# Will this change to a Trainium2 kernel pass its check?

The kernel runs 3 model parts in a row (internlm, longf, tinymoe) on the 8 cores of one Trainium2 chip. It is written with Tile and Bass and kept as a source tree under src/, which a build step joins into one file. The check builds it, runs it in the instruction-level simulator with the race detector on, and compares the outputs with a reference. The source before the change passes.

## The change

~~~diff
--- a/src/common/exchange.py
+++ b/src/common/exchange.py
@@ -13,6 +13,18 @@
         sem = self.handle.sems[self.used]
         self.used += 1
         return sem, first.send(self.tc, self.handle, sem, pairs), wholes
+    def probe(self, landing, src):
+        sems = self.handle.sems[self.used : self.used + 7]
+        self.used += 7
+        gain = 0
+        for rank, arm in first.arms(self.tc, first.ENGINE.Pool):
+            if rank == 0:
+                self.handle.wait_entry_barrier(synchronizes=[landing])
+                continue
+            to, mask = first.route(arm)
+            self.handle.remote_dma(landing, src, remote_sem=sems[rank - 1], pid=to.pnc, routing_id=to.rid, dma_engine_mask=mask)
+            gain = mask.bit_count()
+        return [(sem, gain, [landing]) for sem in sems]
     def collect(self, received, store, *queues):
         first.collect(self.tc, self.handle, received, store, *queues)
     def gather(self, out, src, pattern, **sizes):
--- a/src/internlm/output.py
+++ b/src/internlm/output.py
@@ -21,6 +21,8 @@
     for columns, engine in zip(NEAR, ("act", "dve")):
         share(k, k.parts, plan, i, columns, part[:, columns], engine)
     rows.scatter(link, plan.near_parts[i][:], part[:])
+    if i == 1:
+        plan.probed = link.probe(plan.probe_at[:], part[:, 0:16])
 def near_sum(k, link, plan, i):
     for columns, engine in zip(NEAR, ("act", "dve")):
         sums(k, k.flips, plan, [i], columns, [plan.near_parts[i][:, columns]], plan.y_rows[i][:, columns], engine)
--- a/src/internlm/plan.py
+++ b/src/internlm/plan.py
@@ -22,6 +22,7 @@
         self.y_rows = {i: s.take("y_rows", [ROWS, READ], BF16, "attn1-ffn2") for i in tiles if i}
         self.x_rows = s.take("x_rows", [OWN, WIDTH], BF16, "load-crit2")
         self.first_xT = a.sbuf("first_xT", [P, STEPS, P], BF16, s.at, "attn1-attn2")
+        self.probe_at = a.sbuf("probe_at", [P, 16], BF16, D + 7680, "load-crit2")
         self.y_far = s.take("y_far", [OWN, FAR], BF16, "crit2-moe")
         self.y_first = s.take("y_first", [ROWS, READ], BF16, "crit2-moe")
         self.far = k.nc.dram_tensor("far", [CORES, OWN, FAR], BF16)
--- a/src/schedule.py
+++ b/src/schedule.py
@@ -44,8 +44,8 @@
         self.load(loads1.first_loads(self.k, self.one))
         self.core, self.pool_core = self.k.nc.sync.partition_id(), self.k.nc.gpsimd.partition_id()
         one, two = self.one, self.two
-        arrivals = (*one.near_parts.values(), *one.y_near.values(), *one.far_parts, two.near_mix_all, two.near_parts, two.near_out_rows)
-        self.connect([t[:] for t in arrivals], len(arrivals), spare=LATER_SENDS)
+        arrivals = (*one.near_parts.values(), *one.y_near.values(), *one.far_parts, two.near_mix_all, two.near_parts, two.near_out_rows, one.probe_at)
+        self.connect([t[:] for t in arrivals], len(arrivals) + 6, spare=LATER_SENDS)
     def internlm(self):
         k, p = self.k, self.one
         def kv(i, c):
@@ -86,6 +86,7 @@
     def longf(self):
         k, p = self.k, self.two
         def last_links():
+            self.link.collect(self.one.probed, lambda: None)
             arrivals = (p.mix_all, p.midT_all, *p.parts, self.three.parts, self.three.y_all)
             self.connect([*(t[:] for t in arrivals), self.one.far[:, :, :], self.one.first[:, :, :]], 8, "last")
         group = attention2.near_group()
~~~

## Review

The diff adds probe to src/common/exchange.py, which slices seven semaphores, sends from Pool through first.arms and first.route, and returns waits for collect. This look asks how the class sets handle.sems and used, and what scatter and collect do around that hunk.

~~~text
$ cat -n src/common/exchange.py | sed -n '1,60p'
1	from contextlib import contextmanager
2	from src.common import first
3	from src.common.types import CHIP
4	class Exchange:
5	    def __init__(self, tc, handle, spare):
6	        self.tc, self.handle, self.used = tc, handle, spare
7	    def _send(self, out, src, **pattern):
8	        sem = self.handle.sems[self.used]
9	        self.used += 1
10	        got = self.handle.remote_dma_broadcast_einops(out, src, remote_sem=sem, **pattern)
11	        self.handle.wait_inc(sem, got, acquire=[out])
12	    def to_first(self, wholes, pairs):
13	        sem = self.handle.sems[self.used]
14	        self.used += 1
15	        return sem, first.send(self.tc, self.handle, sem, pairs), wholes
16	    def collect(self, received, store, *queues):
17	        first.collect(self.tc, self.handle, received, store, *queues)
18	    def gather(self, out, src, pattern, **sizes):
19	        self._send(out, src, repeat=pattern, sizes=sizes)
20	    def scatter(self, out, src, pattern, **sizes):
21	        self._send(out, src, rearrange=pattern, sizes=sizes)
22	@contextmanager
23	def exchange(tc, outs, sends, stream=None, spare=0):
24	    with tc.collective(replica_groups=CHIP, shared_outs=outs, sems=sends + spare, stream=stream) as handle:
25	        yield Exchange(tc, handle, spare)
~~~

The class takes semaphores from index spare upward, one per send, out of sends + spare; the waits of collect and the routes lie in src/common/first.py, named by its import. This look asks how arms, route, send and collect there choose ranks, masks, counts and the waiting engine.

~~~text
$ cat -n src/common/first.py | sed -n '1,70p'
1	from concourse.replica_groups import PhysicalAddress, get_dma_mask_from_physical, logical_to_physical_core_id
2	from src.common.types import CORES, ENGINE
3	NODE = 128
4	def arms(tc, *engines):
5	    for arm in tc.SwitchCoreId(list(engines), n=NODE):
6	        yield arm.logical % CORES, arm
7	def route(arm):
8	    phys = int(logical_to_physical_core_id(arm.logical - arm.logical % CORES, arm.node_id_4))
9	    return PhysicalAddress.from_phys(phys, node_id=arm.node_id_4), get_dma_mask_from_physical(arm.pa.phys, phys)
10	def send(tc, handle, sem, pairs):
11	    gains = 0
12	    for rank, arm in arms(tc, ENGINE.Pool):
13	        if rank == 0:
14	            handle.wait_entry_barrier(synchronizes=[landing(0) for landing, _ in pairs])
15	            continue
16	        first, mask = route(arm)
17	        for landing, src in pairs:
18	            handle.remote_dma(landing(rank), src, remote_sem=sem, pid=first.pnc, routing_id=first.rid, dma_engine_mask=mask)
19	        gains += mask.bit_count() * len(pairs) if arm.logical < CORES else 0
20	    return gains
21	def on_first(tc, store):
22	    for rank, _ in arms(tc, ENGINE.SP):
23	        if rank == 0:
24	            store()
25	def collect(tc, handle, received, store, *queues):
26	    for rank, _ in arms(tc, ENGINE.Pool, *queues):
27	        if rank == 0:
28	            for sem, gain, landings in received:
29	                handle.wait_inc(sem, gain, acquire=landings)
30	            store()
~~~

Lines 10 to 20 of src/common/first.py give each rank its own landing and sum mask.bit_count() * len(pairs) for logical cores below CORES; probe gives seven ranks one landing and keeps the last mask's count. Hazards: overlapping remote writes, a wrong gain, a shared address, a blocked Pool. This look, from get_dma_mask_from_physical, asks where the mask size is set.

~~~text
$ grep -rnE 'def get_dma_mask_from_physical|def remote_dma\b|def wait_inc|def wait_entry_barrier|def remote_dma\(|class .*[Rr]ace|def _?check.*race|race_detect' lib/concourse
(library or docs, not printed)
~~~

The hits name race_detector.pyi, timeline_sim.py and bass_interp.py but did not show where the mask size is set. This look, from the import at line 1 of src/common/first.py, asks where get_dma_mask_from_physical lives and which lines describe its engines.

~~~text
$ grep -rnE 'dma_mask_from_physical|def .*dma_mask|def get_dma_engine|_MASK\b|def logical_to_physical_core_id|bit_count' lib/concourse/replica_groups.py
(library or docs, not printed)
~~~

In lib/concourse/replica_groups.py lines 18, 563, 579 and 608 import and use the function; no size appears there. This look, following the same name, asks where it is defined and documented, with the helper names around it, over all of lib/concourse.

~~~text
$ grep -rnE 'def get_dma_mask_from_physical|def get_dma_engine_mask|def .*dma_mask.*\(|dma_engine_mask.*(bits|count|engines)|same.*landing|dma_engine_mask\.bit_count' lib/concourse
(library or docs, not printed)
~~~

The grep pointed to lib/concourse/libnrt.py lines 690 to 702 for get_dma_mask_from_physical. This look reads around them: does the number of mask bits depend on which pair of cores sends, so that the last arm's count, which probe keeps, can differ from each sender's?

~~~text
$ cat -n lib/concourse/libnrt.py | sed -n '635,712p'
(library or docs, not printed)
~~~

Lines 690 to 694 of lib/concourse/libnrt.py show that the mask is computed from the rid and se_id of both ends, so the count may vary by pair; the docstring there places the routing rule in Rust, on Fabric. The earlier grep pointed to lines 60 and 69 of lib/concourse/comms_sim_rust.pyi. What bit counts does that stub state for same and different engines?

~~~text
$ cat -n lib/concourse/comms_sim_rust.pyi | sed -n '30,85p'
(library or docs, not printed)
~~~

Lines 60 to 62 of lib/concourse/comms_sim_rust.pyi give a signature without a bit count, so that question is open; the signature takes the rid and se of both ends. From dma_engine_mask and remote_dma in the hunk, this look asks what docs/ says of mask sizes, of remote write order and of writes by several senders to one place.

~~~text
$ grep -rnE 'remote_dma|engine_mask|engine mask|remote write|two writes|same bytes|write-write|shared_outs' docs
(library or docs, not printed)
~~~

The docs lines did not show mask sizes or how writes by several senders are judged. The earlier grep pointed to lib/concourse/race_detector.pyi from line 41 to 112. What accesses does the detector compare there, and do two unordered writes count?

~~~text
$ cat -n lib/concourse/race_detector.pyi | sed -n '38,117p'
(library or docs, not printed)
~~~

The stub shows a sender clock carried to the receiving core, but, outside PSUM, not how two unordered writes are judged, so the overlapping landing stays open. The plan hunk places probe_at at D + 7680 from load to crit2. Which tiles of src/internlm/plan.py lie there in those phases, and how are near_parts, far_parts and first_xT placed?

~~~text
$ cat -n src/internlm/plan.py | sed -n '1,70p'
1	from src.common.arena import A, B, C, D, Ring
2	from src.common.memory import GATHERED, WORK, WORK_END, X_OWN, Y_ALL
3	from src.common.types import BF16, CORES, F32, P
4	from src.internlm.config import ANGLE_PARTS, CHUNKS, FAR, HEAD, OWN, QUERIES, READ, ROWS, STEPS, TILES, TURNED, WEIGHTS, WIDTH
5	class Plan:
6	    def __init__(self, k):
7	        a = k.arena
8	        tiles = range(TILES)
9	        self.x = [a.sbuf("x", [P, WIDTH], BF16, C + 4096 * i, "load-attn1") for i in tiles]
10	        s, self.w = k.area(C + 20_480, C + 36_864), [[None] * len(WEIGHTS) for _ in range(CHUNKS)]
11	        for w in (1, 2, 0):
12	            for c in range(CHUNKS):
13	                name, width = WEIGHTS[w]
14	                self.w[c][w] = s.take(name, [P, STEPS // CHUNKS, width], BF16, "load-attn1" if w else "load-attn2")
15	        self.xT = Ring(a, "xT", [P, STEPS, P], BF16, A, 2, "attn1")
16	        s = k.area(GATHERED, D + 36_864)
17	        self.near_parts = {i: s.take("near_parts", [P, READ], BF16, "load-attn2") for i in tiles if i}
18	        self.far_parts = [s.take("far_parts", [P, FAR if i else WIDTH], BF16, "load-crit2") for i in tiles]
19	        self.w_o = s.take("w_o", [P, QUERIES, WIDTH], BF16, "load-crit2")
20	        s = k.area(Y_ALL, Y_ALL + 20_480)
21	        self.y_near = {i: s.take("y_near", [P, READ], BF16, "load-attn2") for i in tiles if i}
22	        self.y_rows = {i: s.take("y_rows", [ROWS, READ], BF16, "attn1-ffn2") for i in tiles if i}
23	        self.x_rows = s.take("x_rows", [OWN, WIDTH], BF16, "load-crit2")
24	        self.first_xT = a.sbuf("first_xT", [P, STEPS, P], BF16, s.at, "attn1-attn2")
25	        self.y_far = s.take("y_far", [OWN, FAR], BF16, "crit2-moe")
26	        self.y_first = s.take("y_first", [ROWS, READ], BF16, "crit2-moe")
27	        self.far = k.nc.dram_tensor("far", [CORES, OWN, FAR], BF16)
28	        self.first = k.nc.dram_tensor("first", [CORES, ROWS, READ], BF16)
29	        self.near_part = Ring(a, "near_part", [P, READ], BF16, B + 33_792, 2, "attn1-attn2")
30	        self.far_part = Ring(a, "far_part", [P, WIDTH], BF16, B + 25_600, 2, "proj1-attn2")
31	        self.junk = Ring(a, "junk", [P, WIDTH], BF16, A + 24_576, 1, "load-attn1")
32	        self.xg = Ring(a, "xg", [P, WIDTH], BF16, A + 28_672, 2, "load-attn1")
33	        self.gain = a.sbuf("gain", [P, WIDTH], BF16, B + 25_600, "load-attn1")
34	        self.gain_row = a.sbuf("gain_row", [1, WIDTH], BF16, B + 29_696, "load")
35	        s = k.area(WORK, WORK_END)
36	        self.angles = [
37	            [s.take(name, [P, len(part), HEAD // 2], BF16, "load-attn1") for name in ("cos", "sin")] for part in ANGLE_PARTS
38	        ]
39	        self.root = s.take("root", [P, TILES], F32, "load-attn1")
40	        self.mean_square = s.take("mean_square", [P, TILES], F32, "load-attn1")
41	        self.raw = s.ring("raw", [P, TURNED, HEAD], BF16, 1, "attn1")
42	        self.qk = s.ring("qk", [P, TURNED, HEAD], BF16, 1, "attn1")
43	        self.part = s.ring("part", [P, 2, TURNED, HEAD], BF16, 1, "attn1")
44	        self.qkT = s.take("qkT", [P, TILES, TURNED, P], BF16, "attn1")
45	        self.v = s.take("v", [P, TILES, HEAD], BF16, "attn1")
46	        self.weights = s.ring("weights", [P, TILES, P], BF16, 2, "attn1")
47	        self.weightsT = s.ring("weightsT", [P, TILES, QUERIES, P], BF16, 1, "attn1")
48	        self.small = s.ring("small", [P, 4, QUERIES], F32, 4, "attn1")
49	        self.mix = k.area(X_OWN, Y_ALL).ring("mix", [P, QUERIES, P], BF16, TILES, "attn1-attn2")
50	        self.scaled, self.flipped, self.projected, self.heads, self.scored, self.weighted, self.mixed = {}, {}, {}, {}, {}, {}, {}
51	    def angles_of(self, i):
52	        part = next(n for n, tiles in enumerate(ANGLE_PARTS) if i in tiles)
53	        return [t[:, i - ANGLE_PARTS[part][0], :] for t in self.angles[part]]
~~~

Lines 16 to 19 of src/internlm/plan.py place near_parts, far_parts and w_o from GATHERED up to D + 36_864, and no line shows what lies at D + 7680. This look, from D and GATHERED on lines 1 and 2, asks for the base values, the check the arena makes, and other tiles placed from D.

~~~text
$ grep -rnE '^(A|B|C|D|GATHERED|WORK|WORK_END|X_OWN|Y_ALL)\b.* = |^[A-Z_, ]+ = .*\b[ABCD]\b|\bD\b( [+]|,|\))|^(READ|FAR|WIDTH|OWN|ROWS|LATER_SENDS|TILES)\b|def (sbuf|take|area)|(raise|assert) .*' src
src/tinymoe/config.py:2:WIDTH = 1536
src/tinymoe/plan.py:28:        d = k.area(D + 3520, GATHERED)
src/tinymoe/plan.py:35:        self.hidden = k.area(D, D + 1536).ring("hidden3", [P, HIDDEN_STEPS, TOKENS], BF16, 2, "moe-moe2")
src/schedule.py:26:LATER_SENDS = 8
src/internlm/config.py:3:WIDTH = 2048
src/internlm/config.py:4:TILES = TOKENS // 128
src/internlm/config.py:15:READ = 768
src/internlm/config.py:16:FAR = WIDTH - READ
src/internlm/config.py:17:OWN = TILES * ROWS
src/internlm/plan.py:1:from src.common.arena import A, B, C, D, Ring
src/internlm/plan.py:16:        s = k.area(GATHERED, D + 36_864)
src/common/arena.py:4:A, B, C, D = (n * SLOT for n in range(4))
src/common/arena.py:22:        assert at % 32 == 0 and at + size <= END, (name, at, size)
src/common/arena.py:25:            assert not clash, f"{name} and {other} share bytes"
src/common/arena.py:30:    def sbuf(self, name, shape, dtype, at, life):
src/common/arena.py:34:        assert bank + -(-prod(shape[1:]) * BYTES[dtype] // BANK) <= 8, name
src/common/arena.py:43:        assert self.at <= self.end, f"{name} ends at {self.at}, past {self.end}"
src/common/arena.py:45:    def take(self, name, shape, dtype, life):
src/common/arena.py:52:    def take(self, name, shape, dtype):
src/common/arena.py:61:    def take(self):
src/common/consts.py:3:ROWS = P // CORES
src/common/memory.py:1:from src.common.arena import C, D, END
src/common/memory.py:4:X_OWN = WEIGHTS2 + 23_040
src/common/memory.py:5:Y_ALL = X_OWN + 2560
src/common/memory.py:7:WORK = BIASES + 1792
src/common/memory.py:8:WORK_END = END
src/common/memory.py:9:EARLY = C
src/common/memory.py:10:LATE = C + 12_288
src/common/memory.py:11:GATHERED = D + 8192
src/common/program.py:28:    def area(self, start=CONSTANTS_END, end=END):
src/longf/config.py:2:WIDTH = 768
src/longf/config.py:3:TILES = TOKENS // 128
src/longf/config.py:11:OWN = TOKENS // 8
src/longf/config.py:23:ROWS = ROW_NORMS + len(NORMS)
src/longf/plan.py:43:        s = k.area(D + 3520, D + 8192)
src/longf/plan.py:46:        self.near_out_rows = a.sbuf("near_out_rows", [NEAR, WIDTH], BF16, D, "load-crit2")
src/longf/plan.py:47:        s = k.area(D + 1536, D + 3520)
src/longf/plan.py:66:        s = k.area(D + 28_672, D + 36_864)
src/build.py:87:            assert isinstance(n.ctx, ast.Load) and n.lineno == n.end_lineno, f"{at}: not supported"
~~~

Line 11 of src/common/memory.py puts GATHERED at D + 8192, above probe_at, and src/common/arena.py line 25 asserts against clashes; src/longf/plan.py line 43 opens an area from D + 3520 to D + 8192, still unread. The open question that weighs most: how do the docs say that the race detector judges overlapping writes of several DMAs or cores?

~~~text
$ grep -rnE 'WAW|write-after-write|[Tt]wo (cores|senders|writes|DMAs|writers)|unordered (write|DMA)|several (cores|senders|writers)|nothing orders|race detector (reports|raises|checks|compares)' docs
(library or docs, not printed)
~~~

The docs lines did not show how the detector judges overlapping writes by several cores. Seven senders writing one probe_at without waits between them weighs most. Open: mask sizes, the longf area at D + 3520, and Pool's order. Does the check report a data race?

## Verdict

1. The change makes ranks 1 to 7 send part[:, 0:16] to rank 0. Each sender has its own semaphore (sems[rank - 1]), but all seven write the same landing, probe_at.
2. Before, send (src/common/first.py, lines 10 to 20) used landing(rank) for each sender, so the destination depended on the rank. The probe has no such index, and its seven remote_dma calls have no wait between senders. The wait_inc calls in collect are made for rank 0 alone and stand between no two of these sends.
3. Semaphores: exchange allots sends + spare and starts at spare. The new arrival plus six adds seven, and probe takes seven. That supply closes if the other sends stay as before.
4. Gain: send sums mask.bit_count() * len(pairs) over arms below CORES; probe keeps the last arm's count for all seven waits. The mask is computed from the rid and se_id of both ends (lib/concourse/libnrt.py, lines 690 to 694). Its size was not read, so a wrong count, and with it a deadlock or early wait, stays open.
5. Memory: 16 BF16 columns at D + 7680 end at D + 7712, below GATHERED at D + 8192. The longf area from D + 3520 was not read; line 25 of src/common/arena.py asserts against clashes. Open, but less likely.
6. Pool's order between the probe and collect was not read and stays open.
7. The overlapping writes weigh most. The detector's rule for them was not read; it likely reports them.

Forecast: data race.

## The check

~~~text
tile_stack_internlm_longf_tinymoe.py: 40 modules, 1537 lines
E   concourse.bass_interp.WorkerRaceCondition: Worker process crashed during simulation: 1 (exit code 1)
E   Worker 1 raised bass_rust.RaceCondition: Multi-core race on probe_at_39_149: prior op issued by core 3, current op issued by core 1 (detected on core 0)
E   WRITE(probe_at_39_149) without proper synchronization with prior op WRITE(probe_at_39_149) that updates collective_11_88 to 16, but this WRITE only waited on collective_11_88 >= 0.
E   Prior Instruction I-827 :  PL RemoteDMAHostgenTriggerAnt wait:S[monotonic_255]>=R[Pool_monotonic_255_cnt] out=[dt.bfloat16@probe_at_39_149_set:[[16, 128], [1, 16]]] in=[dt.bfloat16@near_part_179_808_set:[[768, 128], [1, 16]]] local_sem_update=SyncUpdate(sync_type='semaphore', id=162, ant_name='DMAHOSTGEN2_88', update_mode='sem-add-imm', update_value=16, update_reg=None) dma_engine_masks=[65535] alu_ops=[0] n_srcs=[1] n_dsts=[1] dst_core_ids=[4] dst_routing_ids=[0] dst_write_sems=[132] dst_write_sem_names=['collective_11_88'] src_core_ids=[256] src_read_sems=[256] src_read_sem_names=['']  layer=timed_kernel
E   Current Instruction I-825 :  PL RemoteDMAHostgenTriggerAnt wait:S[monotonic_255]>=R[Pool_monotonic_255_cnt] out=[dt.bfloat16@probe_at_39_149_set:[[16, 128], [1, 16]]] in=[dt.bfloat16@near_part_179_808_set:[[768, 128], [1, 16]]] local_sem_update=SyncUpdate(sync_type='semaphore', id=162, ant_name='DMAHOSTGEN2_88', update_mode='sem-add-imm', update_value=16, update_reg=None) dma_engine_masks=[65535] alu_ops=[0] n_srcs=[1] n_dsts=[1] dst_core_ids=[4] dst_routing_ids=[0] dst_write_sems=[130] dst_write_sem_names=['collective_9_88'] src_core_ids=[256] src_read_sems=[256] src_read_sem_names=['']  layer=timed_kernel
E   Prior WRITE AP: PhysicalAccessPattern(ap=[[16, 128], [1, 16]], offset=0, dtype=dt.bfloat16, dynamic_ap_info=None, memref='probe_at_39_149', memsetref='probe_at_39_149_set', shape_register=None, bass_ap=None)
E   Current WRITE AP: PhysicalAccessPattern(ap=[[16, 128], [1, 16]], offset=0, dtype=dt.bfloat16, dynamic_ap_info=None, memref='probe_at_39_149', memsetref='probe_at_39_149_set', shape_register=None, bass_ap=None)
E   Shadow view of prior WRITE:413
E   Shadow view of current WRITE:413
E   Prior Instruction Traceback:
E     File "test_sim_stack_internlm_longf_tinymoe.py", line 1161, in test_tile_stack_internlm_longf_tinymoe
E       _rtest()
E     File "test_sim_stack_internlm_longf_tinymoe.py", line 867, in test_tile_stack_internlm_longf_tinymoe
E       _ret = tile_stack_internlm_longf_tinymoe_kernel(tc, ins, outs)
E     File "src/main.py:11, in tile_stack_internlm_longf_tinymoe_kernel
E       schedule__run(tc, ins, outs, stack)
E     File "src/schedule.py:191, in schedule__run
E       s.play(steps)
E     File "src/schedule.py:40, in play
E       self.steps[step.name](*step.numbers)
E     File "src/schedule.py:78, in <lambda>
E       "near_part": lambda i: internlm_output__near_part(k, self.link, p, i),
E     File "src/internlm/output.py:25, in internlm_output__near_part
E       plan.probed = link.probe(plan.probe_at[:], part[:, 0:16])
E     File "src/common/exchange.py:25, in probe
E       self.handle.remote_dma(landing, src, remote_sem=sems[rank - 1], pid=to.pnc, routing_id=to.rid, dma_engine_mask=mask)
E     File "concourse/tile.py", line 1128, in remote_dma
E   Current Instruction Traceback:
E     File "test_sim_stack_internlm_longf_tinymoe.py", line 1161, in test_tile_stack_internlm_longf_tinymoe
E       _rtest()
E     File "test_sim_stack_internlm_longf_tinymoe.py", line 867, in test_tile_stack_internlm_longf_tinymoe
E       _ret = tile_stack_internlm_longf_tinymoe_kernel(tc, ins, outs)
E     File "src/main.py:11, in tile_stack_internlm_longf_tinymoe_kernel
E       schedule__run(tc, ins, outs, stack)
E     File "src/schedule.py:191, in schedule__run
E       s.play(steps)
E     File "src/schedule.py:40, in play
E       self.steps[step.name](*step.numbers)
E     File "src/schedule.py:78, in <lambda>
...
E     File "src/common/exchange.py:25, in probe
E       self.handle.remote_dma(landing, src, remote_sem=sems[rank - 1], pid=to.pnc, routing_id=to.rid, dma_engine_mask=mask)
E     File "concourse/tile.py", line 1128, in remote_dma
1 failed
~~~

## Finding the cause

The check answered with a data race: line 25 of src/common/exchange.py writes probe_at from core 3 and core 1 on core 0. A place per sender may be a cure. From to_first in src/common/exchange.py and send in src/common/first.py, this look asks how the old callers index landing by rank and which wholes they pass.

~~~text
$ grep -rnE 'to_first|\.collect\(|landing|wholes|D \+ |probe' src
src/tinymoe/output.py:12:    plan.landed = link.to_first([plan.y_all[:]], [(lambda rank: plan.y_all[:, rank, :], plan.total[:])])
src/tinymoe/plan.py:28:        d = k.area(D + 3520, GATHERED)
src/tinymoe/plan.py:35:        self.hidden = k.area(D, D + 1536).ring("hidden3", [P, HIDDEN_STEPS, TOKENS], BF16, 2, "moe-moe2")
src/tinymoe/plan.py:39:        s = k.area(GATHERED, GATHERED + 10_240)
src/schedule.py:47:        arrivals = (*one.near_parts.values(), *one.y_near.values(), *one.far_parts, two.near_mix_all, two.near_parts, two.near_out_rows, one.probe_at)
src/schedule.py:89:            self.link.collect(self.one.probed, lambda: None)
src/schedule.py:165:            lambda: self.link.collect(
src/internlm/output.py:12:def sums(k, banks, plan, tiles, columns, landings, out, engine):
src/internlm/output.py:16:    shares = [(k.consts.owners(n, len(tiles)), landing) for n, landing in enumerate(landings)]
src/internlm/output.py:25:        plan.probed = link.probe(plan.probe_at[:], part[:, 0:16])
src/internlm/output.py:41:        landings = [plan.far_parts[i][:, columns.start - first_far(i) : columns.stop - first_far(i)] for i in tiles]
src/internlm/output.py:43:        sums(k, k.far, plan, tiles, columns, landings, out, ("act", "dve")[n % 2])
src/internlm/output.py:48:    plan.landed = link.to_first([plan.far[:, :, :], plan.first[:, :, :]], pairs)
src/internlm/output.py:65:    link.collect([plan.landed], store, ENGINE.SP)
src/internlm/plan.py:16:        s = k.area(GATHERED, D + 36_864)
src/internlm/plan.py:25:        self.probe_at = a.sbuf("probe_at", [P, 16], BF16, D + 7680, "load-crit2")
src/common/first.py:14:            handle.wait_entry_barrier(synchronizes=[landing(0) for landing, _ in pairs])
src/common/first.py:17:        for landing, src in pairs:
src/common/first.py:18:            handle.remote_dma(landing(rank), src, remote_sem=sem, pid=first.pnc, routing_id=first.rid, dma_engine_mask=mask)
src/common/first.py:28:            for sem, gain, landings in received:
src/common/first.py:29:                handle.wait_inc(sem, gain, acquire=landings)
src/common/rows.py:2:def scatter(link, landing, part):
src/common/rows.py:3:    link.scatter(landing, part, "R (S t) c -> S (R t) c", t=part.shape[0] // CORES)
src/common/consts.py:18:        self.owned = area.take("owned", [P, PAD + ROWS + PAD], BF16, "load-out")
src/common/consts.py:29:        self.spread_owners(self.owned[:, PAD : PAD + ROWS])
src/common/memory.py:11:GATHERED = D + 8192
src/common/exchange.py:12:    def to_first(self, wholes, pairs):
src/common/exchange.py:15:        return sem, first.send(self.tc, self.handle, sem, pairs), wholes
src/common/exchange.py:16:    def probe(self, landing, src):
src/common/exchange.py:22:                self.handle.wait_entry_barrier(synchronizes=[landing])
src/common/exchange.py:25:            self.handle.remote_dma(landing, src, remote_sem=sems[rank - 1], pid=to.pnc, routing_id=to.rid, dma_engine_mask=mask)
src/common/exchange.py:27:        return [(sem, gain, [landing]) for sem in sems]
src/common/exchange.py:29:        first.collect(self.tc, self.handle, received, store, *queues)
src/longf/plan.py:43:        s = k.area(D + 3520, D + 8192)
src/longf/plan.py:47:        s = k.area(D + 1536, D + 3520)
src/longf/plan.py:62:        s = k.area(GATHERED + 12_288, GATHERED + 20_480)
src/longf/plan.py:66:        s = k.area(D + 28_672, D + 36_864)
src/longf/own.py:63:    plan.landed = link.to_first([plan.midT_all[:]], [(lambda rank: plan.midT_all[:, rank], y)])
src/longf/attention.py:53:        at = 2 * HEADS * HEAD + h * HEAD
~~~

The same message leaves open whether more bytes fit at D + 7680. From lines 43 and 47 of src/longf/plan.py, which open areas from D + 3520 to D + 8192 and from D + 1536 to D + 3520, this look asks what is taken there and in which phases, so that a wider probe_at has room.

~~~text
$ cat -n src/longf/plan.py | sed -n '1,72p'
1	from src.common.arena import D
2	from src.common.memory import BIASES, EARLY, GATHERED, LATE, WEIGHTS2, WORK, WORK_END, X_OWN, Y_ALL
3	from src.common.types import BF16, CORES, F32, P
4	from src.longf.config import HALF, HEADS, HIDDEN_STEPS, NEAR, NEAR_OWN, NEAR_TILES, OWN, QKV, ROWS, STEPS, TILES, TOKENS, WIDTH
5	class Plan:
6	    def __init__(self, k):
7	        a = k.arena
8	        s = k.area(WEIGHTS2, X_OWN)
9	        self.w_qkv = s.take("w2_qkv", [P, STEPS, QKV], BF16, "load-attn2")
10	        self.w_o = s.take("w2_o", [P, STEPS, WIDTH], BF16, "load-ffn2")
11	        self.w_up = s.take("w2_up", [P, STEPS, HIDDEN_STEPS * P], BF16, "load-ffn2")
12	        self.w_down = s.take("w2_down", [P, HIDDEN_STEPS, WIDTH], BF16, "load-ffn2")
13	        s = k.area(BIASES, WORK)
14	        self.rows = s.take("rows", [ROWS, WIDTH], BF16, "load-ffn2")
15	        self.b_up = s.take("b_up", [HIDDEN_STEPS, P], BF16, "load-ffn2")
16	        self._attention(k)
17	        self._near(k)
18	        self._own(k)
19	    def _attention(self, k):
20	        s = k.area(EARLY, LATE)
21	        self.weights = s.ring("weights2", [P, 3, P], BF16, 4, "attn2-crit2")
22	        self.weightsT = s.ring("weights2T", [P, 3, P], BF16, 4, "attn2-crit2")
23	        self.small = s.ring("small2", [P, 4, HEADS], F32, 4, "attn2-crit2")
24	        self.qkv = s.take("qkv2", [P, TILES, QKV], BF16, "attn2-crit2")
25	        self.qkT = s.take("qk2T", [P, 2, TOKENS], BF16, "attn2-crit2")
26	        s = k.area(WORK, WORK_END - 1760)
27	        self.mix = s.take("mix2", [P, TOKENS], BF16, "attn2-ffn2")
28	        self.mix_all = s.take("mix2_all", [P, CORES, OWN], BF16, "attn2-ffn2")
29	        self.near_wide = s.take("near_wide", [NEAR, WIDTH], BF16, "crit2")
30	        self.scored, self.weighted, self.flipped = {}, {}, {}
31	    def _near(self, k):
32	        a = k.arena
33	        s = k.area(LATE, LATE + 24_576)
34	        self.xT = s.ring("x2T", [P, STEPS, P], BF16, 2, "attn2-crit2")
35	        self.near_mix = s.take("near_mix", [P, NEAR], BF16, "attn2-crit2")
36	        self.near_mask = s.take("near_mask", [NEAR, NEAR_TILES * P], BF16, "attn2-crit2")
37	        self.picks = [s.take("pick", [P, NEAR], BF16, "attn2-crit2") for _ in range(2)]
38	        self.near_hidden = s.take("near_hidden", [P, HIDDEN_STEPS, NEAR], BF16, "crit2")
39	        self.near_midT = s.take("near_midT", [P, STEPS, NEAR], BF16, "crit2")
40	        self.near_part = s.take("near_part", [NEAR, WIDTH], BF16, "crit2")
41	        self.near_rows = s.take("near_rows", [NEAR_OWN, WIDTH], BF16, "crit2")
42	        self.near_owners = s.take("near_owners", [NEAR, NEAR_OWN], BF16, "attn2-crit2")
43	        s = k.area(D + 3520, D + 8192)
44	        self.near_mix_all = s.take("near_mix_all", [P, CORES, NEAR], BF16, "load-crit2")
45	        self.near_parts = s.take("near_parts", [NEAR, WIDTH], BF16, "load-crit2")
46	        self.near_out_rows = a.sbuf("near_out_rows", [NEAR, WIDTH], BF16, D, "load-crit2")
47	        s = k.area(D + 1536, D + 3520)
48	        self.norms = s.take("norms", [P, 2, HALF], BF16, "attn2-ffn2")
49	        self.params = s.take("params", [P, 2 * STEPS + 1, 8], F32, "attn2-ffn2")
50	        s = k.area(WORK_END - 1760, WORK_END)
51	        self.scratch = s.ring("scratch2", [P, 24], F32, 2, "crit2-ffn2")
52	    def _own(self, k):
53	        s = k.area(X_OWN, Y_ALL)
54	        self.total = s.take("total2", [P, STEPS, OWN], BF16, "ffn2")
55	        self.midT = s.take("mid2T", [P, STEPS, OWN], BF16, "ffn2")
56	        s = k.area(WEIGHTS2, WEIGHTS2 + 4608)
57	        self.hidden = s.take("hidden2", [P, HIDDEN_STEPS, TOKENS], BF16, "ffn2-out")
58	        self.wide = s.take("wide2", [P, HALF], BF16, "ffn2-out")
59	        self.y = s.take("y2", [P, HALF], BF16, "ffn2-out")
60	        s = k.area(WEIGHTS2 + 4608, WEIGHTS2 + 13_824)
61	        self.part = [s.take("part2", [P, CORES, STEPS // 2, OWN], BF16, "moe") for _ in range(2)]
62	        s = k.area(GATHERED + 12_288, GATHERED + 20_480)
63	        self.midT_all = s.take("mid2T_all", [P, CORES, STEPS, OWN], BF16, "ffn2")
64	        self.x_own = s.take("x2_own", [P, HALF], BF16, "ffn2")
65	        self.eighth = s.take("b_down_eighth", [P, STEPS], F32, "ffn2")
66	        s = k.area(D + 28_672, D + 36_864)
67	        self.parts = [s.take("parts2", [P, CORES, STEPS // 2 * OWN], BF16, "ffn2") for _ in range(2)]
~~~

Lines 22 and 25 of src/common/arena.py assert alignment and no clash. This look asks how lifetimes are compared there and how the size of a tile is computed, so that the width of a probe_at with seven places can be checked against them.

~~~text
$ cat -n src/common/arena.py | sed -n '1,65p'
1	from math import prod
2	from src.common.types import BYTES
3	SLOT = 36_864
4	A, B, C, D = (n * SLOT for n in range(4))
5	SMALL = 4 * SLOT
6	END = 212_800
7	BANK = 2048
8	PHASES = ("load", "attn1", "proj1", "attn2", "crit2", "ffn2", "moe", "moe2", "out")
9	def size_of(shape, dtype):
10	    return -(-prod(shape[1:]) * BYTES[dtype] // 32) * 32
11	class Arena:
12	    def __init__(self, tc, stack):
13	        self.pool = stack.enter_context(tc.sbuf_pool(name="arena", bufs=1))
14	        self.banks = stack.enter_context(tc.psum_pool(name="banks", bufs=1))
15	        self.spots = []
16	        self.count = 0
17	    def fresh(self, name):
18	        self.count += 1
19	        return f"{name}_{self.count}"
20	    def claim(self, name, at, size, life):
21	        first, last = (PHASES.index(x) for x in (life.split("-") * 2)[:2])
22	        assert at % 32 == 0 and at + size <= END, (name, at, size)
23	        for other, lo, hi, since, until in self.spots:
24	            clash = at < hi and lo < at + size and first <= until and since <= last
25	            assert not clash, f"{name} and {other} share bytes"
26	        self.spots.append((name, at, at + size, first, last))
27	    def put(self, name, shape, dtype, at):
28	        label = self.fresh(name)
29	        return self.pool.tile(list(shape), dtype, name=label, tag=label, offset=at)
30	    def sbuf(self, name, shape, dtype, at, life):
31	        self.claim(name, at, size_of(shape, dtype), life)
32	        return self.put(name, shape, dtype, at)
33	    def psum(self, name, shape, dtype, bank):
34	        assert bank + -(-prod(shape[1:]) * BYTES[dtype] // BANK) <= 8, name
35	        label = self.fresh(name)
36	        return self.banks.tile(list(shape), dtype, name=label, tag=label, offset=bank * BANK)
37	class Area:
38	    def __init__(self, arena, start, end):
39	        self.arena, self.at, self.end = arena, start, end
40	    def _room(self, name, shape, dtype, count=1):
41	        at = self.at
42	        self.at += size_of(shape, dtype) * count
43	        assert self.at <= self.end, f"{name} ends at {self.at}, past {self.end}"
44	        return at
45	    def take(self, name, shape, dtype, life):
46	        return self.arena.sbuf(name, shape, dtype, self._room(name, shape, dtype), life)
47	    def ring(self, name, shape, dtype, count, life):
48	        return Ring(self.arena, name, shape, dtype, self._room(name, shape, dtype, count), count, life)
49	class Banks:
50	    def __init__(self, arena, banks, width=1):
51	        self.arena, self.places, self.turn = arena, banks[::width], 0
52	    def take(self, name, shape, dtype):
53	        bank = self.places[self.turn % len(self.places)]
54	        self.turn += 1
55	        return self.arena.psum(name, shape, dtype, bank)
56	class Ring:
57	    def __init__(self, arena, name, shape, dtype, at, count, life):
58	        self.arena, self.name, self.shape, self.dtype, self.at, self.count, self.turn = arena, name, list(shape), dtype, at, count, 0
59	        self.size = size_of(shape, dtype)
60	        arena.claim(name, at, self.size * count, life)
61	    def take(self):
62	        at = self.at + self.size * (self.turn % self.count)
63	        self.turn += 1
64	        return self.arena.put(self.name, self.shape, self.dtype, at)
~~~

src/common/first.py lines 14 to 20 pass landing(rank), and src/tinymoe/output.py line 12 gives it as plan.y_all[:, rank, :] with the whole tile for the wait; arena.py line 24 compares bytes and phases. This look, from lib/concourse/tile.py in the traceback, asks where remote_dma, wait_inc and wait_entry_barrier start.

~~~text
$ grep -rnE 'def (remote_dma|wait_inc|wait_entry_barrier|collective|_check_remote|_synchroniz\w*|_acquire\w*)\b' lib/concourse/tile.py
(library or docs, not printed)
~~~

The arena's comparison of bytes and phases is known, but who else lies past D + 7712 is not. From line 28 of src/tinymoe/plan.py, which opens an area from D + 3520 to GATHERED, this look asks which phases its tiles claim.

~~~text
$ cat -n src/tinymoe/plan.py | sed -n '20,45p'
20	            self.down.append(a.sbuf("down", [P, HIDDEN_STEPS, WIDTH], BF16, lower, lower_life))
21	        s = k.area(WORK + 2048, WORK_END - 1760)
22	        self.gated = s.ring("gated", [P, HIDDEN_STEPS, TOKENS], F32, 2, "moe-moe2")
23	        self.lifted = s.ring("lifted", [P, HIDDEN_STEPS, TOKENS], F32, 2, "moe-moe2")
24	        self.hT = s.take("hT", [P, STEPS, TOKENS], BF16, "moe-moe2")
25	        self.root = s.take("root3", [P, TOKENS], F32, "moe-moe2")
26	        self.factor = s.take("factor", [P, EXPERTS, TOKENS], F32, "moe-moe2")
27	        source = SOURCE_WIDTH // P
28	        d = k.area(D + 3520, GATHERED)
29	        self.scale = d.take("scale3", [TOKENS, 1], F32, "moe")
30	        self.high = d.take("high", [TOKENS, 1], BF16, "moe")
31	        self.low = d.take("low", [TOKENS, 1], F32, "moe")
32	        self.scales = d.take("scales", [TOKENS, 2, TOKENS], BF16, "moe")
33	        self.yT = d.take("yT", [P, source, TOKENS], BF16, "moe-moe2")
34	        self.squares = d.take("squares", [P, source, TOKENS], BF16, "moe")
35	        self.hidden = k.area(D, D + 1536).ring("hidden3", [P, HIDDEN_STEPS, TOKENS], BF16, 2, "moe-moe2")
36	        self.gain_raw = s.take("gain3", [P, STEPS // 2, 2], BF16, "attn2-moe2")
37	        self.gain = s.take("gain3_wide", [P, STEPS // 2, 2], F32, "attn2-moe2")
38	        self.gates = s.take("gates", [TOKENS, EXPERTS], BF16, "attn2-moe2")
39	        s = k.area(GATHERED, GATHERED + 10_240)
40	        self.parts = s.take("parts3", [TOKENS, CORES, COLUMNS], BF16, "ffn2-out")
41	        self.y_all = s.take("y3_all", [TOKENS, CORES, COLUMNS], BF16, "ffn2-out")
42	        self.total = s.take("total3", [TOKENS, COLUMNS], BF16, "ffn2-out")
43	        self.part = a.sbuf("part3", [TOKENS, WIDTH], BF16, C, "moe2-out")
~~~

The tinymoe tiles at D + 3520 live in moe and moe2, after crit2, so they cannot clash with a wider probe_at. The grep pointed to lib/concourse/tile.py lines 727, 1108 and 1200. This look asks whether several wait_inc calls may name the whole tile or whether each should name the part its own semaphore covers.

~~~text
$ cat -n lib/concourse/tile.py | sed -n '727,805p'
(library or docs, not printed)
~~~

The earlier grep also pointed to lib/concourse/tile.py line 1108 for remote_dma and line 1200 for wait_entry_barrier, which the failing call and probe use. This look asks what the barrier synchronizes.

~~~text
$ cat -n lib/concourse/tile.py | sed -n '1150,1229p'
(library or docs, not printed)
~~~

Lines 727 to 805 of lib/concourse/tile.py let acquire name buffers written by peers, and this core's later accesses to them wait for the arrivals; nothing there speaks against one place per wait. Does one place per rank in probe_at, as to_first has it in y_all, end the race?

The race detector names two writes of probe_at_39_149 on core 0, the prior by core 3 and the current by core 1, both with the access pattern [[16, 128], [1, 16]] at offset 0. Both come from line 25 of src/common/exchange.py: each rank from 1 to 7 sends to the same landing. Core 3 updates collective_11_88 and core 1 updates collective_9_88, and the current write had waited on collective_11_88 only up to 0, so nothing orders them. Seven semaphores tell the arrivals apart, but they do not separate the bytes. The older send in src/common/first.py, line 18, used landing(rank). The change set the race off by giving probe_at one place of 16 columns and passing it unindexed.

~~~diff
--- a/src/common/exchange.py
+++ b/src/common/exchange.py
@@ -19,12 +19,12 @@
         gain = 0
         for rank, arm in first.arms(self.tc, first.ENGINE.Pool):
             if rank == 0:
-                self.handle.wait_entry_barrier(synchronizes=[landing])
+                self.handle.wait_entry_barrier(synchronizes=[landing[:]])
                 continue
             to, mask = first.route(arm)
-            self.handle.remote_dma(landing, src, remote_sem=sems[rank - 1], pid=to.pnc, routing_id=to.rid, dma_engine_mask=mask)
+            self.handle.remote_dma(landing[:, rank, :], src, remote_sem=sems[rank - 1], pid=to.pnc, routing_id=to.rid, dma_engine_mask=mask)
             gain = mask.bit_count()
-        return [(sem, gain, [landing]) for sem in sems]
+        return [(sem, gain, [landing[:, rank, :]]) for rank, sem in enumerate(sems, 1)]
     def collect(self, received, store, *queues):
         first.collect(self.tc, self.handle, received, store, *queues)
     def gather(self, out, src, pattern, **sizes):
--- a/src/internlm/output.py
+++ b/src/internlm/output.py
@@ -22,7 +22,7 @@
         share(k, k.parts, plan, i, columns, part[:, columns], engine)
     rows.scatter(link, plan.near_parts[i][:], part[:])
     if i == 1:
-        plan.probed = link.probe(plan.probe_at[:], part[:, 0:16])
+        plan.probed = link.probe(plan.probe_at, part[:, 0:16])
 def near_sum(k, link, plan, i):
     for columns, engine in zip(NEAR, ("act", "dve")):
         sums(k, k.flips, plan, [i], columns, [plan.near_parts[i][:, columns]], plan.y_rows[i][:, columns], engine)
--- a/src/internlm/plan.py
+++ b/src/internlm/plan.py
@@ -22,7 +22,7 @@
         self.y_rows = {i: s.take("y_rows", [ROWS, READ], BF16, "attn1-ffn2") for i in tiles if i}
         self.x_rows = s.take("x_rows", [OWN, WIDTH], BF16, "load-crit2")
         self.first_xT = a.sbuf("first_xT", [P, STEPS, P], BF16, s.at, "attn1-attn2")
-        self.probe_at = a.sbuf("probe_at", [P, 16], BF16, D + 7680, "load-crit2")
+        self.probe_at = a.sbuf("probe_at", [P, CORES, 16], BF16, D + 7680, "load-crit2")
         self.y_far = s.take("y_far", [OWN, FAR], BF16, "crit2-moe")
         self.y_first = s.take("y_first", [ROWS, READ], BF16, "crit2-moe")
         self.far = k.nc.dram_tensor("far", [CORES, OWN, FAR], BF16)
~~~

The check likely passes. The eight places of 32 bytes span D + 7680 to D + 7936, below GATHERED at D + 8192, so the arena likely accepts them. If the mask of another rank has a different bit count, a wait may still hang.

~~~text
tile_stack_internlm_longf_tinymoe.py: 40 modules, 1537 lines
E   concourse.bass_interp.DeadlockException: Deadlock detected!
Core 1 deadlocked waiting for Sem97 (barrier_Pool_Activation_PE_DVE_SP_release), sem=0 is_ge 1 in I-11777:  PE EventSemaphore wait:S[barrier_Pool_Activation_PE_DVE_SP_release]>=1  update:S[barrier_Pool_Activation_PE_DVE_SP_release]--1
Core 1 deadlocked waiting for Sem97 (barrier_Pool_Activation_PE_DVE_SP_release), sem=0 is_ge 1 in I-11775: ACT EventSemaphore wait:S[barrier_Pool_Activation_PE_DVE_SP_release]>=1  update:S[barrier_Pool_Activation_PE_DVE_SP_release]--1
Core 1 deadlocked waiting for Sem97 (barrier_Pool_Activation_PE_DVE_SP_release), sem=0 is_ge 1 in I-11779: DVE EventSemaphore wait:S[barrier_Pool_Activation_PE_DVE_SP_release]>=1  update:S[barrier_Pool_Activation_PE_DVE_SP_release]--1
Core 1 deadlocked waiting for Sem97 (barrier_Pool_Activation_PE_DVE_SP_release), sem=0 is_ge 1 in I-11781:  SP EventSemaphore wait:S[barrier_Pool_Activation_PE_DVE_SP_release]>=1  update:S[barrier_Pool_Activation_PE_DVE_SP_release]--1
(cores stuck: [0, 1, 2, 3, 4, 5, 6, 7]; every core's waits and its program are in check.log)
1 failed
~~~

The message no longer names a race, which answers that one place per rank ended it; a deadlock follows, with core 1 at a barrier and all eight cores stuck. From its pointer to check.log, this look asks what the Pool engines and core 0 wait for, with which counts.

~~~text
$ grep -rnE 'deadlocked waiting for .*(collective|DMAHOSTGEN|remote|I-[0-9]+: +PL)|Core 0 deadlocked' check.log
2672: I-842:  PL RemoteDMAHostgenTriggerAnt deps=[I-812] no_sync_deps=[I-300] wait:S[monotonic_255]>=R[Pool_monotonic_255_cnt] out=[dt.bfl [WORKER 1] Core 0 deadlocked
2673: Core 0 deadlocked waiting for Sem97 (barrier_Pool_Activation_PE_DVE_SP_release), sem=0 is_ge 1 in instruction I-11739
2674: Core 0 deadlocked waiting for Sem96 (barrier_Pool_Activation_PE_DVE_SP_gather), sem=3 is_ge 4 in instruction I-11745
2675: Core 0 deadlocked waiting for Sem97 (barrier_Pool_Activation_PE_DVE_SP_release), sem=0 is_ge 1 in instruction I-11741
2676: Core 0 deadlocked waiting for Sem97 (barrier_Pool_Activation_PE_DVE_SP_release), sem=0 is_ge 1 in instruction I-11737
2677: Core 0 deadlocked waiting for Sem133 (collective_12_88), sem=8 is_ge 16 in instruction I-14180
~~~

Line 2677 of check.log answers: core 0 waits at I-14180 for collective_12_88, which stands at 8 while the wait asks for 16. The count kept by probe is the last arm's. Does a count kept for each rank, from the arms below CORES as line 19 of src/common/first.py has it, end the deadlock?

Line 2677 of check.log names core 0 waiting for Sem133 (collective_12_88), which stands at 8, until it is at least 16. In src/common/exchange.py the probe sets gain to mask.bit_count() in each arm except those of rank 0, so the value of the last arm of the node's 128 remains and is used for all seven waits. The mask is computed from the rid and se_id of sender and receiver (lib/concourse/libnrt.py, lines 690 to 694), so its size can differ between senders: the earlier race message shows 65535, which has 16 bits, for cores 1 and 3, while this semaphore gained 8. The wait in collect asks for more than its sender will ever give, and the barrier behind it stays closed. The line gain = mask.bit_count() in the change set it off.

~~~diff
--- a/src/common/exchange.py
+++ b/src/common/exchange.py
@@ -16,15 +16,16 @@
     def probe(self, landing, src):
         sems = self.handle.sems[self.used : self.used + 7]
         self.used += 7
-        gain = 0
+        gains = {}
         for rank, arm in first.arms(self.tc, first.ENGINE.Pool):
             if rank == 0:
                 self.handle.wait_entry_barrier(synchronizes=[landing[:]])
                 continue
             to, mask = first.route(arm)
             self.handle.remote_dma(landing[:, rank, :], src, remote_sem=sems[rank - 1], pid=to.pnc, routing_id=to.rid, dma_engine_mask=mask)
-            gain = mask.bit_count()
-        return [(sem, gain, [landing[:, rank, :]]) for rank, sem in enumerate(sems, 1)]
+            if arm.logical < first.CORES:
+                gains[rank] = mask.bit_count()
+        return [(sem, gains[rank], [landing[:, rank, :]]) for rank, sem in enumerate(sems, 1)]
     def collect(self, received, store, *queues):
         first.collect(self.tc, self.handle, received, store, *queues)
     def gather(self, out, src, pattern, **sizes):
~~~

The check likely passes. Each wait then asks for the bit count of its own sender's mask, so the wait on collective_12_88 likely asks for 8 and is met. A further stop on core 0 would likely come from another order on Pool.

~~~text
tile_stack_internlm_longf_tinymoe.py: 40 modules, 1538 lines
Relative error of output 0 in the simulator: 3.788e-03
Relative error of output 1 in the simulator: 7.064e-03
Relative error of output 2 in the simulator: 8.037e-03
1 passed
~~~

The fix was run again with one part left out at a time (lines of the changed kernel):
- src/common/exchange.py:19: needed; without it: E   NameError: name 'gains' is not defined
- src/common/exchange.py:22: not needed, the check passes without it.
- src/common/exchange.py:25: needed; without it: E   AssertionError: remote DMA transfer[0] dst covers 32768 bytes but src covers 4096; every operand of a transfer must cover the same bytes (an SBUF operand counts every partition it covers)
- src/internlm/output.py:25: not needed, the check passes without it.
- src/internlm/plan.py:25: needed; without it: E   IndexError: too many indices for AP: access pattern is 2-dimensional, but 3 were indexed

What is left of the fix, which passes:

~~~diff
--- a/src/common/exchange.py
+++ b/src/common/exchange.py
@@ -16,15 +16,16 @@
     def probe(self, landing, src):
         sems = self.handle.sems[self.used : self.used + 7]
         self.used += 7
-        gain = 0
+        gains = {}
         for rank, arm in first.arms(self.tc, first.ENGINE.Pool):
             if rank == 0:
                 self.handle.wait_entry_barrier(synchronizes=[landing])
                 continue
             to, mask = first.route(arm)
-            self.handle.remote_dma(landing, src, remote_sem=sems[rank - 1], pid=to.pnc, routing_id=to.rid, dma_engine_mask=mask)
-            gain = mask.bit_count()
-        return [(sem, gain, [landing]) for sem in sems]
+            self.handle.remote_dma(landing[:, rank, :], src, remote_sem=sems[rank - 1], pid=to.pnc, routing_id=to.rid, dma_engine_mask=mask)
+            if arm.logical < first.CORES:
+                gains[rank] = mask.bit_count()
+        return [(sem, gains[rank], [landing[:, rank, :]]) for rank, sem in enumerate(sems, 1)]
     def collect(self, received, store, *queues):
         first.collect(self.tc, self.handle, received, store, *queues)
     def gather(self, out, src, pattern, **sizes):
--- a/src/internlm/plan.py
+++ b/src/internlm/plan.py
@@ -22,7 +22,7 @@
         self.y_rows = {i: s.take("y_rows", [ROWS, READ], BF16, "attn1-ffn2") for i in tiles if i}
         self.x_rows = s.take("x_rows", [OWN, WIDTH], BF16, "load-crit2")
         self.first_xT = a.sbuf("first_xT", [P, STEPS, P], BF16, s.at, "attn1-attn2")
-        self.probe_at = a.sbuf("probe_at", [P, 16], BF16, D + 7680, "load-crit2")
+        self.probe_at = a.sbuf("probe_at", [P, CORES, 16], BF16, D + 7680, "load-crit2")
         self.y_far = s.take("y_far", [OWN, FAR], BF16, "crit2-moe")
         self.y_first = s.take("y_first", [ROWS, READ], BF16, "crit2-moe")
         self.far = k.nc.dram_tensor("far", [CORES, OWN, FAR], BF16)
~~~

## Why

In src/common/exchange.py, probe sent from ranks 1 to 7 into the same bytes of probe_at on core 0. Each sender had its own semaphore, but nothing ordered the writes: the first run reported a RaceCondition between core 3, updating collective_11_88, and core 1, updating collective_9_88. With one place per rank, the next run named no race.

The verdict was right; the first try slipped by leaving gain at the last arm's bit count for all seven waits. That run deadlocked: core 0 waited for collective_12_88 to reach 16, and it stood at 8. With each rank's own count as well, the check passed.

In these sends to rank 0, landings chosen by rank with counts from the senders' own masks held, while one shared landing raced and the last arm's count on all seven waits hung.

Read before the verdict: src/common/exchange.py:1-60, src/common/first.py:1-70, lib/concourse/libnrt.py:635-712, lib/concourse/comms_sim_rust.pyi:30-85, lib/concourse/race_detector.pyi:38-117, src/internlm/plan.py:1-70.
